# Will this change to a Trainium2 kernel pass its check?

The kernel runs 3 model parts in a row (ditl, mixerb, mamba370) on the 8 cores of one Trainium2 chip. It is written with Tile and Bass and kept as a source tree under src/, which a build step joins into one file. The check builds it, runs it in the instruction-level simulator with the race detector on, and compares the outputs with a reference. The source before the change passes.

## The change

~~~diff
--- a/src/ditl/loads.py
+++ b/src/ditl/loads.py
@@ -7,8 +7,8 @@
     for load in (
         (sb("d.condb"), [(sb("d.condb")[:], ins["ditl_cond"][:, :].rearrange("o (p f) -> (o p) f", f=1))]),
         tile(0),
+        tile(1),
         (sb("d.wmod01"), [(sb("d.wmod01")[:], wmod[:, 0:4])]),
-        tile(1),
         tile(2),
         tile(3),
     ):
@@ -18,10 +18,8 @@
         (rows[0:1, :], ctx.row("ditl_b_q")),
         (rows[1:2, :], ctx.row("ditl_b_k")),
         (rows[2:10, :], ctx.rows("ditl_b_up")),
-    ]), (sb("d.bmodb"), [
-        (sb("d.bmodb")[:, 0:2], ins["ditl_b_mod"][0:2048].rearrange("(v p k) -> p v k", v=2, k=8)),
-        (sb("d.bmodb")[:, 2:4], ins["ditl_b_mod"][3072:5120].rearrange("(v k p) -> p v k", v=2, p=128)),
-    ])])
+        (rows[10:26, :], ins["ditl_b_mod"][3072:5120].rearrange("(o p) -> o p", p=128)),
+    ]), (sb("d.bmodb"), [(sb("d.bmodb")[:], ins["ditl_b_mod"][0:2048].rearrange("(v p k) -> p v k", v=2, k=8))])])
     burst([(sb("d.w" + n), [(sb("d.w" + n)[:], ins["ditl_w_" + n][:, :].rearrange("(p k) f -> p k f", k=8))]) for n in ("q", "k", "v")])
     bmod = ins["ditl_b_mod"][:].rearrange("(o v p) -> o v p", o=1, p=1024)
     burst([
--- a/src/ditl/mod.py
+++ b/src/ditl/mod.py
@@ -15,10 +15,11 @@
     return ctx.exchange.gather(
         ctx.sb("d.modg")[0:8, 2048 * c : 2048 * c + 2048], ctx.sb("d.modrow")[0:128:32, c, :], "R g f -> S R (g f)")
 def bias(ctx):
-    nc, raw, cols = ctx.nc, ctx.sb("d.bmodb"), ctx.sb("d.bmodc")
-    for v in range(2):
-        nc.vector.tensor_copy(cols[:, 2 * v], raw[:, 2 * v])
-        nc.vector.tensor_single_scalar(cols[:, 2 * v + 1], raw[:, 2 * v + 1], 1.0, OP.add)
+    nc, cols, vec = ctx.nc, ctx.sb("d.bmodc"), ctx.sb("d.vec.cols")
+    nc.vector.tensor_copy(cols[:, 0], ctx.sb("d.bmodb")[:, 0])
+    nc.vector.tensor_single_scalar(cols[:, 1], ctx.sb("d.bmodb")[:, 1], 1.0, OP.add)
+    nc.gpsimd.tensor_copy(cols[:, 2], vec[:, 10:18])
+    nc.gpsimd.tensor_single_scalar(cols[:, 3], vec[:, 18:26], 1.0, OP.add)
 def columns(ctx, bank, dst, second):
     nc, sb = ctx.nc, ctx.sb
     b = ctx.bank(bank, (P, 2, 8), F32, "modc")
--- a/src/ditl/plan.py
+++ b/src/ditl/plan.py
@@ -3,7 +3,7 @@
 from src.common.types import BF16, F32, P
 def regions():
     r = Region
-    return vectors.regions("d.vec", 10, "start", "d.norm", "d.ffn") + [
+    return vectors.regions("d.vec", 26, "start", "d.norm", "d.ffn") + [
         *(r(f"d.in{m}", (P, 1024), BF16, "start", "d.norm") for m in range(4)),
         r("d.condb", (P, 1), BF16, "start", "start"),
         r("d.cond", (P, 2), F32, "start", "start"),
@@ -13,7 +13,7 @@
         r("d.modrow", (P, 3, 512), BF16, "start", "d.attn"),
         r("d.modg", (8, 6144), BF16, "start", "d.ffn"),
         r("d.bmod", (1, 2, 1024), BF16, "start", "d.ffn"),
-        r("d.bmodb", (P, 4, 8), BF16, "start", "d.norm"),
+        r("d.bmodb", (P, 2, 8), BF16, "start", "d.norm"),
         r("d.bmodc", (P, 4, 8), F32, "d.norm", "d.attn"),
         r("d.mod01", (P, 16), F32, "d.norm", "d.norm"),
         r("d.mod34", (P, 16), F32, "d.attn", "d.proj"),
--- a/src/ditl/scores.py
+++ b/src/ditl/scores.py
@@ -10,10 +10,7 @@
         warm.fill(ctx, fill)
         nmax = sb("d.nmax")[:, 4 * h + m : 4 * h + m + 1]
         nc.vector.tensor_reduce(nmax, bank[:], AX.X, OP.max, negate=True)
-        if h == 0:
-            nc.scalar.activation(sb("d.dmax")[:, h, m], sb("c.ident")[:], ACT.Copy, scale=nmax)
-        else:
-            nc.gpsimd.tensor_single_scalar(sb("d.dmax")[:, h, m], sb("c.ident")[:], nmax, OP.mult)
+        nc.gpsimd.tensor_single_scalar(sb("d.dmax")[:, h, m], sb("c.ident")[:], nmax, OP.mult)
 def exponentials(ctx, h):
     nc, sb = ctx.nc, ctx.sb
     for n in range(4):
--- a/src/mamba370/loads.py
+++ b/src/mamba370/loads.py
@@ -11,8 +11,10 @@
         pieces.append((rows[8 + 4 * f : 12 + 4 * f, :], taps[:, 2048 + 128 * f : 2176 + 128 * f]))
     cols = [(sb("s.hcolb")[0:P:32, i : i + 1], ins["mamba370_" + n][:].rearrange("(p o) -> p o", o=1)) for i, n in enumerate(("dt_bias", "a_log"))]
     return [(rows, pieces), (sb("s.skip4"), [(sb("s.skip4")[:], ctx.row("mamba370_skip"))]), (sb("s.hcolb"), cols)]
+def out(ctx):
+    ctx.stream.burst([(ctx.sb("s.wo"), [(ctx.sb("s.wo")[:], ctx.tiles(ctx.ins["mamba370_w_o"][:, :]))])])
 def weights(ctx, hold=None):
-    ins, sb, w = ctx.ins, ctx.sb, ctx.sb("s.w")
+    ins, w = ctx.ins, ctx.sb("s.w")
     pid = ctx.stream.pid(ctx.nc.sync)
     ctx.stream.burst([
         (w, [
@@ -21,6 +23,5 @@
             (w[:, :, PUT:GATE], ctx.tiles(ins["mamba370_w_u"][:, 2048:2304])),
             (w[:, :, GATE:DT], ctx.tiles(ins["mamba370_w_z"][:, :])),
         ]),
-        (sb("s.wo"), [(sb("s.wo")[:], ctx.tiles(ins["mamba370_w_o"][:, :]))]),
     ], hold=hold)
 
--- a/src/mamba370/plan.py
+++ b/src/mamba370/plan.py
@@ -6,11 +6,11 @@
     r = Region
     return vectors.regions("s.vec", 26, EARLY, "d.out", "s.proj") + [
         r("s.w", (P, 8, 776), BF16, SINCE, "s.scan"),
-        r("s.wo", (P, 2, 1024), BF16, SINCE, "s.out"),
-        r("s.skip4", (1, 4), BF16, EARLY, "d.out"),
-        r("s.skiprow", (1, 256), BF16, EARLY, "d.out"),
+        r("s.wo", (P, 2, 1024), BF16, "d.ffn", "s.out"),
+        r("s.skip4", (1, 4), BF16, EARLY, "m.tok0"),
+        r("s.skiprow", (1, 256), BF16, EARLY, "m.tok0"),
         r("s.skip", (P, 2), F32, EARLY, "s.scan"),
-        r("s.hcolb", (P, 2), BF16, EARLY, "d.out"),
+        r("s.hcolb", (P, 2), BF16, EARLY, "m.tok0"),
         r("s.hcol", (P, 4), F32, EARLY, "s.scan"),
         r("s.wdt", (P, 8, P), BF16, EARLY, "s.scan"),
         r("s.diag", (P, 16, P), BF16, EARLY, "s.scan"),
--- a/src/mamba370/prep.py
+++ b/src/mamba370/prep.py
@@ -1,4 +1,3 @@
-from src.common import vectors
 from src.common.types import ACT, F32, OP, P
 from src.mamba370.config import DT
 def weights(ctx):
@@ -10,28 +9,29 @@
         nc.vector.tensor_tensor(w[:, k, 0 : DT + 4], w[:, k, 0 : DT + 4], w[:, 6 + k, 0 : DT + 4], OP.add)
         nc.vector.tensor_single_scalar(wo[:, k], wo[:, k], vec[:, 24 + k : 25 + k], OP.mult)
     nc.vector.tensor_copy(sb("s.wdt")[:, :, 0:P:32], w[:, :, DT : DT + 4])
+def constants(ctx):
+    nc, sb, neg = ctx.nc, ctx.sb, ctx.sb("s.neg")
+    nc.gpsimd.memset(sb("s.hcolb")[:], 0.0)
+    nc.gpsimd.memset(neg[:], 0.0)
+    nc.gpsimd.affine_select(out=neg[:], in_=neg[:], pattern=[[1, P]], compare_op=OP.is_ge, fill=-1e30, base=0, channel_multiplier=-1)
+    nc.gpsimd.memset(sb("s.minus")[:], -1.0)
+    nc.gpsimd.memset(sb("s.onesf")[:], 1.0)
+    nc.gpsimd.memset(sb("s.u")[:, :, 0:4], 0.0)
+    nc.gpsimd.memset(sb("s.wdt")[:], 0.0)
 def taps(ctx):
     nc, sb = ctx.nc, ctx.sb
     for i in range(16):
         nc.gpsimd.tensor_scalar(sb("s.diag")[:, i], sb("c.ident")[:], sb("s.vec.cols")[:, i : i + 1], 0.5, OP.mult, OP.mult)
-    nc.gpsimd.memset(sb("s.u")[:, :, 0:4], 0.0)
-    nc.gpsimd.memset(sb("s.wdt")[:], 0.0)
-def heads(ctx, bank):
+def heads(ctx):
     nc, sb = ctx.nc, ctx.sb
-    vectors.columns(ctx, "s.vec", bank)
-    neg, hcol, skip = sb("s.neg"), sb("s.hcol"), sb("s.skiprow")
-    nc.gpsimd.memset(neg[:], 0.0)
-    nc.gpsimd.affine_select(out=neg[:], in_=neg[:], pattern=[[1, P]], compare_op=OP.is_ge, fill=-1e30, base=0, channel_multiplier=-1)
+    nc.scalar.activation(sb("s.hcol")[:, 2:3], sb("s.hcolb")[:, 1:2], ACT.Exp)
+    nc.vector.tensor_copy(sb("s.hcol")[:, 0:1], sb("s.hcolb")[:, 0:1])
     nc.vector.tensor_copy(sb("s.eye")[:], sb("c.ident")[:, 0:P:32])
-    nc.vector.memset(sb("s.minus")[:], -1.0)
-    nc.vector.memset(sb("s.onesf")[:], 1.0)
-    nc.vector.memset(hcol[:], 0.0)
-    for h in range(4):
-        nc.vector.tensor_copy(hcol[32 * h : 32 * h + 1, 0:2], sb("s.hcolb")[32 * h : 32 * h + 1, :])
-    nc.scalar.activation(hcol[:, 2:3], hcol[:, 1:2], ACT.Exp)
-    nc.vector.tensor_copy(skip[:].rearrange("p (h e) -> p h e", e=64), sb("s.skip4")[:].unsqueeze(2).to_broadcast([1, 4, 64]))
+def skip(ctx, bank):
+    nc, sb, row = ctx.nc, ctx.sb, ctx.sb("s.skiprow")
+    nc.vector.tensor_copy(row[:].rearrange("p (h e) -> p h e", e=64), sb("s.skip4")[:].unsqueeze(2).to_broadcast([1, 4, 64]))
     b = ctx.bank(bank, (P, 2), F32, "skip")
     for f in range(2):
-        nc.tensor.matmul(b[:, f : f + 1], skip[:, 128 * f : 128 * f + 128], sb("c.ones")[0:1, 0:1], start=True, stop=True)
+        nc.tensor.matmul(b[:, f : f + 1], row[:, 128 * f : 128 * f + 128], sb("c.ones")[0:1, 0:1], start=True, stop=True)
     nc.vector.tensor_copy(sb("s.skip")[:], b[:])
 
--- a/src/mamba370/proj.py
+++ b/src/mamba370/proj.py
@@ -1,6 +1,6 @@
 from src.common.types import ACT, F32, OP, P
 from src.mamba370.config import GATE
-U_BANKS, CONV_BANKS, Z_BANK = {2: 1, 3: 2, 0: 3, 1: 1}, {2: 4, 3: 5, 0: 4, 1: 5}, 6
+U_BANKS, CONV_BANKS, Z_BANK = {2: 1, 3: 2, 0: 3, 1: 4}, {2: 5, 3: 6, 0: 4, 1: 5}, 6
 def moving(ctx, k):
     return ctx.sb("s.nG")[:, :, k, :].rearrange("p r (a i) -> p a r i", a=2)
 def multiply(ctx, out, weights):
--- a/src/mamba370/scan.py
+++ b/src/mamba370/scan.py
@@ -1,5 +1,5 @@
 from src.common.types import ACT, BF16, F32, OP, P
-RUN_BANKS, LINK_BANK, V_BANK, MIX_BANKS = (0, 1, 2, 3), 4, 5, (6, 4)
+RUN_BANKS, LINK_BANK, V_BANK, MIX_BANKS = (0, 1, 2, 3), 4, 5, (4, 5)
 def exponents(ctx):
     nc, sb = ctx.nc, ctx.sb
     run, neg, minus = sb("s.runT"), sb("s.neg"), sb("s.minus")
--- a/src/mixerb/plan.py
+++ b/src/mixerb/plan.py
@@ -2,8 +2,8 @@
 from src.common.arena import Region
 from src.common.types import BF16, F32, P
 from src.mixerb.config import BLOCKS, COLS
-SMALL, SINCE = "start", "d.ffn"
-DOWN_SINCE = {0: "d.ffn", 1: "d.ffn"}
+SMALL = "start"
+UP_SINCE, DOWN_SINCE = {0: "start", 1: "d.ffn"}, {0: "d.proj", 1: "d.ffn"}
 def regions():
     r = Region
     out = [
@@ -16,14 +16,14 @@
         out += [
             r(f"m.g{n}", (P, COLS), BF16, SMALL, tok),
             r(f"m.b{n}", (P, COLS), BF16, SMALL, tok),
-            r(f"m.wtu{n}", (P, 2, 384), BF16, SINCE, tok),
-            r(f"m.wtd{n}", (P, 3, P), BF16, SINCE, tok),
+            r(f"m.wtu{n}", (P, 2, 384), BF16, UP_SINCE[n], tok),
+            r(f"m.wtd{n}", (P, 3, P), BF16, UP_SINCE[n], tok),
             r(f"m.btd{n}", (1, P), BF16, SMALL, tok),
-            r(f"m.wup{n}", (P, 6, 768), BF16, SINCE, ch),
+            r(f"m.wup{n}", (P, 6, 768), BF16, UP_SINCE[n], ch),
             r(f"m.wdn{n}", (P, 6, 768), BF16, DOWN_SINCE[n], ch),
             r(f"m.bdn{n}", (1, 768), BF16, SMALL, ch),
             r(f"m.bc{n}", (P, 6), BF16, SMALL, "m.tok0"),
-            r(f"m.bup{n}", (P, 6), F32, SINCE, ch),
+            r(f"m.bup{n}", (P, 6), F32, "d.ffn", ch),
             r(f"m.st{n}", (P, 2, 6), F32, tok, ch),
             r(f"m.mv{n}", (P, 4), F32, tok, tok),
             r(f"m.mw{n}", (P, 4), F32, tok, ch),
--- a/src/schedule.py
+++ b/src/schedule.py
@@ -27,6 +27,7 @@
     ditl_loads.first(ctx)
     nc.scalar.preload_act_table(ACT.Exp)
     consts.build(ctx)
+    mamba_prep.constants(ctx)
     fold.build(ctx)
     mod.silu(ctx)
     ex.open([sb("d.modg")])
@@ -35,7 +36,8 @@
     ditl_loads.proj(ctx)
     ditl_loads.up(ctx)
     ctx.stream.burst(mamba_loads.small(ctx) + mixer_loads.small(ctx, 0) + mixer_loads.small(ctx, 1))
-    warm.fill(ctx, 16)
+    mixer_loads.up(ctx, 0)
+    warm.fill(ctx, 14)
     norm_in.stats(ctx)
     norm_in.normalize(ctx)
     vectors.columns(ctx, "d.vec", 2)
@@ -43,10 +45,14 @@
     mod.columns(ctx, 1, sb("d.mod01"), 0)
     warm.fill(ctx, 4)
     project = qkv.Project(ctx)
+    ex.open([sb("d.modg")])
     for k in range(8):
         norm_in.transpose(ctx, k)
         if k > 2:
             project.add(k - 3)
+    mod.partial(ctx, 1, 3, nc.scalar.copy)
+    mod.partial(ctx, 2, 4, nc.scalar.copy)
+    ex.arrive(mod.gather(ctx, 1) + mod.gather(ctx, 2), [sb("d.modg")])
     for k in range(5, 8):
         project.add(k)
     project.finish()
@@ -55,11 +61,7 @@
     warm.fill(ctx, 3)
     scores.maxima(ctx, 0, 0)
     scores.maxima(ctx, 1, 0)
-    ex.open([sb("d.modg")])
     scores.exponentials(ctx, 0)
-    mod.partial(ctx, 1, 5, nc.vector.tensor_copy)
-    mod.partial(ctx, 2, 6, nc.vector.tensor_copy)
-    ex.arrive(mod.gather(ctx, 1) + mod.gather(ctx, 2), [sb("d.modg")])
     scores.exponentials(ctx, 1)
     attend.values(ctx, 0)
     ex.open([sb("d.mixG")])
@@ -70,30 +72,32 @@
     mod.state_rows(ctx, 5, sb("d.mod2"))
     mod.columns(ctx, 6, sb("d.mod34"), 1)
     proj.own_rows(ctx, 3)
-    warm.fill(ctx, 5, sb("d.mixT")[:])
+    warm.fill(ctx, 3, sb("d.mixT")[:])
 def ditl_feed_forward(ctx):
     nc, sb, ex = ctx.nc, ctx.sb, ctx.exchange
     ditl_loads.down(ctx, proj.project(ctx))
+    mixer_loads.down(ctx, 0)
     norm_mid.normalize(ctx)
     ex.open([sb("d.h2G")])
     warm.fill(ctx, 4)
     norm_mid.send(ctx)
     warm.fill(ctx, 1, sb("d.n2S")[:, 7].rearrange("p k t -> p (k t)"))
     mod.all_rows(ctx, (3, 4), sb("d.mod5"))
-    mamba_prep.heads(ctx, 6)
+    vectors.columns(ctx, "s.vec", 6)
+    mamba_prep.heads(ctx)
     nc.scalar.preload_act_table(ACT.Gelu_apprx_tanh)
-    warm.fill(ctx, 8)
+    warm.fill(ctx, 5)
     begun = up.up(ctx)
     ditl_out.fold(ctx)
     mamba_prep.taps(ctx)
-    mixer_loads.up(ctx, 0, begun)
-    mixer_loads.down(ctx, 0)
-    mixer_loads.up(ctx, 1)
+    mixer_loads.up(ctx, 1, begun)
+    mixer_loads.down(ctx, 1)
+    mamba_loads.out(ctx)
     ex.open([sb("d.partG")])
     down.down(ctx)
     mixer_prep.turn(ctx, 0, 6)
     mixer_prep.fold(ctx, 0, 6)
-    warm.fill(ctx, 4)
+    warm.fill(ctx, 3)
     ex.open([sb("m.xG0"), sb("m.hG0"), sb("d.y0G")], sems=3)
     ditl_out.finish(ctx)
 def mixer(ctx):
@@ -110,15 +114,15 @@
             ex.arrive(ditl_out.send(ctx, 2), [sb("d.y0G")], sem=2)
             mixer_prep.turn(ctx, 1, 4)
             mixer_prep.fold(ctx, 1, 4)
+            mamba_prep.skip(ctx, 4)
         else:
             mamba_prep.weights(ctx)
-        warm.fill(ctx, 11, h[:])
+        warm.fill(ctx, 5, h[:])
         begun = token.up(ctx, n)
         banks = token.down(ctx, n)
         channel.normalize(ctx, n, banks)
         if n == 0:
-            mixer_loads.down(ctx, 1, begun)
-            mamba_loads.weights(ctx)
+            mamba_loads.weights(ctx, begun)
         else:
             ditl_out.store(ctx)
         warm.fill(ctx, 8)
@@ -141,33 +145,34 @@
     ex.arrive(mamba_norm.send(ctx, 0), [sb("s.nG")], block=True)
     channel.fold_rows(ctx, 1, 2)
     ex.arrive(mixer_out.send(ctx, 1), [sb("m.y1G")], sem=1)
-    warm.fill(ctx, 13, sb("s.nT")[:].rearrange("p k t -> p (k t)"))
+    warm.fill(ctx, 6, sb("s.nT")[:].rearrange("p k t -> p (k t)"))
     steps.start(ctx)
     nc.scalar.preload_act_table(ACT.Exp)
     mamba_proj.features(ctx, 2)
     mamba_proj.features(ctx, 3)
+    mamba_proj.conv(ctx, 2)
     steps.run(ctx)
     mamba_proj.features(ctx, 0)
-    mamba_proj.conv(ctx, 2)
     mamba_proj.conv(ctx, 3)
     mamba_proj.features(ctx, 1)
+    exponents = scan.exponents(ctx)
+    steps.columns(ctx)
     mamba_proj.conv(ctx, 0)
-    steps.columns(ctx)
-    exponents = scan.exponents(ctx)
+    scan.fade(ctx, 0, exponents)
     mamba_proj.conv(ctx, 1)
-    scan.fade(ctx, 0, exponents)
+    scan.link(ctx)
     scan.fade(ctx, 1, exponents)
-    scan.link(ctx)
-    mamba_proj.gate(ctx, 0)
     scan.scaled_values(ctx)
     scan.weigh(ctx, 0)
+    mamba_proj.gate(ctx, 0)
     scan.weigh(ctx, 1)
     scan.fade(ctx, 2, exponents)
-    scan.fade(ctx, 3, exponents)
     scan.mix(ctx, 0)
     mamba_proj.gate(ctx, 1)
+    scan.fade(ctx, 3, exponents)
     scan.weigh(ctx, 2)
     scan.weigh(ctx, 3)
+    warm.fill(ctx, 4)
     scan.mix(ctx, 1)
     mixer_out.store(ctx)
     ex.open([sb("s.partG0"), sb("s.partG1")], sems=2)
~~~

## Review

The change moves loads, region lifetimes, PSUM bank numbers, the mod gather and the Mamba preparation. The first question is which files src/ holds and which of them place memory, banks, semaphores and queues.

~~~text
$ wc -l src/*
    1 src/NAME
  206 src/build.py
   48 src/common/arena.py
   16 src/common/consts.py
   16 src/common/context.py
   19 src/common/exchange.py
   32 src/common/fold.py
   18 src/common/norm.py
    5 src/common/order.py
   21 src/common/stream.py
   15 src/common/types.py
   10 src/common/vectors.py
    8 src/common/warm.py
   21 src/ditl/attend.py
   16 src/ditl/config.py
   15 src/ditl/down.py
   46 src/ditl/loads.py
   46 src/ditl/mod.py
   32 src/ditl/norm_in.py
   30 src/ditl/norm_mid.py
   26 src/ditl/out.py
   59 src/ditl/plan.py
   24 src/ditl/proj.py
   25 src/ditl/qkv.py
   23 src/ditl/scores.py
   14 src/ditl/up.py
    5 src/main.py
   13 src/mamba370/config.py
   25 src/mamba370/loads.py
   22 src/mamba370/norm_in.py
   54 src/mamba370/out.py
   45 src/mamba370/plan.py
   36 src/mamba370/prep.py
   25 src/mamba370/proj.py
   46 src/mamba370/scan.py
   25 src/mamba370/steps.py
   53 src/mixerb/channel.py
   12 src/mixerb/config.py
   12 src/mixerb/gather.py
   28 src/mixerb/loads.py
    7 src/mixerb/out.py
   47 src/mixerb/plan.py
   23 src/mixerb/prep.py
   25 src/mixerb/token.py
  178 src/schedule.py
 1473 total
~~~

The listing gave src/common/arena.py for memory, src/common/exchange.py and stream.py for semaphores and queues, and src/schedule.py for order. The question here is in which order the stages run before the change.

~~~text
$ cat -n src/schedule.py | sed -n '1,80p'
1	from contextlib import ExitStack
2	from src.common import arena, consts, fold, vectors, warm
3	from src.common.context import Ctx
4	from src.common.types import ACT, ENG
5	from src.ditl import attend, config as ditl_config, down, loads as ditl_loads, mod, norm_in, norm_mid, out as ditl_out, plan as ditl_plan, proj, qkv, scores, up
6	from src.mamba370 import config as mamba_config, loads as mamba_loads, norm_in as mamba_norm, out as mamba_out, plan as mamba_plan
7	from src.mamba370 import prep as mamba_prep, proj as mamba_proj, scan, steps
8	from src.mixerb import channel, config as mixer_config, gather, loads as mixer_loads, out as mixer_out, plan as mixer_plan, prep as mixer_prep, token
9	STAGES = ["start", "d.norm", "d.qkv", "d.attn", "d.proj", "d.ffn", "d.out", "m.tok0", "m.ch0", "m.tok1", "m.ch1", "s.proj", "s.scan", "s.out"]
10	def shard_spec():
11	    return {**ditl_config.SPEC, **mixer_config.SPEC, **mamba_config.SPEC}
12	def run(tc, ins, outs):
13	    with ExitStack() as stack:
14	        sbuf, psum = arena.open_pools(stack, tc)
15	        last = STAGES[-1]
16	        regions = consts.regions(last) + fold.regions(last) + ditl_plan.regions() + mixer_plan.regions() + mamba_plan.regions()
17	        ctx = Ctx(tc, ins, outs, arena.Arena(sbuf, psum, regions, STAGES))
18	        stack.enter_context(tc.manual_schedule(engines={ENG.PE, ENG.Activation, ENG.DVE, ENG.Pool, ENG.SP}))
19	        ditl_start(ctx)
20	        ditl_attention(ctx)
21	        ditl_feed_forward(ctx)
22	        mamba(ctx, mixer(ctx))
23	        ctx.exchange.close()
24	def ditl_start(ctx):
25	    nc, sb, ex = ctx.nc, ctx.sb, ctx.exchange
26	    ctx.stream.pid(nc.vector)
27	    ditl_loads.first(ctx)
28	    nc.scalar.preload_act_table(ACT.Exp)
29	    consts.build(ctx)
30	    fold.build(ctx)
31	    mod.silu(ctx)
32	    ex.open([sb("d.modg")])
33	    mod.partial(ctx, 0, 0, nc.scalar.copy)
34	    ex.arrive(mod.gather(ctx, 0), [sb("d.modg")])
35	    ditl_loads.proj(ctx)
36	    ditl_loads.up(ctx)
37	    ctx.stream.burst(mamba_loads.small(ctx) + mixer_loads.small(ctx, 0) + mixer_loads.small(ctx, 1))
38	    warm.fill(ctx, 16)
39	    norm_in.stats(ctx)
40	    norm_in.normalize(ctx)
41	    vectors.columns(ctx, "d.vec", 2)
42	    mod.bias(ctx)
43	    mod.columns(ctx, 1, sb("d.mod01"), 0)
44	    warm.fill(ctx, 4)
45	    project = qkv.Project(ctx)
46	    for k in range(8):
47	        norm_in.transpose(ctx, k)
48	        if k > 2:
49	            project.add(k - 3)
50	    for k in range(5, 8):
51	        project.add(k)
52	    project.finish()
53	def ditl_attention(ctx):
54	    nc, sb, ex = ctx.nc, ctx.sb, ctx.exchange
55	    warm.fill(ctx, 3)
56	    scores.maxima(ctx, 0, 0)
57	    scores.maxima(ctx, 1, 0)
58	    ex.open([sb("d.modg")])
59	    scores.exponentials(ctx, 0)
60	    mod.partial(ctx, 1, 5, nc.vector.tensor_copy)
61	    mod.partial(ctx, 2, 6, nc.vector.tensor_copy)
62	    ex.arrive(mod.gather(ctx, 1) + mod.gather(ctx, 2), [sb("d.modg")])
63	    scores.exponentials(ctx, 1)
64	    attend.values(ctx, 0)
65	    ex.open([sb("d.mixG")])
66	    attend.values(ctx, 1)
67	    attend.turn(ctx)
68	    attend.send(ctx)
69	    mixer_prep.select(ctx)
70	    mod.state_rows(ctx, 5, sb("d.mod2"))
71	    mod.columns(ctx, 6, sb("d.mod34"), 1)
72	    proj.own_rows(ctx, 3)
73	    warm.fill(ctx, 5, sb("d.mixT")[:])
74	def ditl_feed_forward(ctx):
75	    nc, sb, ex = ctx.nc, ctx.sb, ctx.exchange
76	    ditl_loads.down(ctx, proj.project(ctx))
77	    norm_mid.normalize(ctx)
78	    ex.open([sb("d.h2G")])
79	    warm.fill(ctx, 4)
80	    norm_mid.send(ctx)
~~~

The listing gave 48 lines for src/common/arena.py. The question here is how regions receive addresses.

~~~text
$ cat -n src/common/arena.py | sed -n '1,48p'
1	from src.common.types import F32, P, PSUM, size_of
2	LIMIT = 207 * 1024
3	BANK = 2048
4	class Region:
5	    def __init__(self, name, shape, dtype, first, last):
6	        self.name, self.shape, self.dtype, self.first, self.last = name, list(shape), dtype, first, last
7	        n = size_of(dtype)
8	        for d in shape[1:]:
9	            n *= d
10	        self.bytes = (n + 63) // 64 * 64
11	        self.offset = None
12	def pack(regions, stages):
13	    index = {s: i for i, s in enumerate(stages)}
14	    placed, top = [], 0
15	    for r in sorted(regions, key=lambda r: -r.bytes):
16	        a, b = index[r.first], index[r.last]
17	        assert a <= b, r.name
18	        busy = sorted((q.offset, q.offset + q.bytes) for q in placed if index[q.first] <= b and a <= index[q.last])
19	        at = 0
20	        for lo, hi in busy:
21	            if at + r.bytes <= lo:
22	                break
23	            at = max(at, hi)
24	        r.offset = at
25	        placed.append(r)
26	        top = max(top, at + r.bytes)
27	    assert top <= LIMIT, f"the plan needs {top} bytes of SBUF"
28	    return top
29	class Arena:
30	    def __init__(self, sbuf, psum, regions, stages):
31	        self.sbuf, self.psum = sbuf, psum
32	        self.used = pack(regions, stages)
33	        self.regions = {r.name: r for r in regions}
34	        assert len(self.regions) == len(regions), "two regions with one name"
35	        self.tiles, self.count = {}, 0
36	    def __getitem__(self, name):
37	        if name not in self.tiles:
38	            r = self.regions[name]
39	            self.tiles[name] = self.sbuf.tile(r.shape, r.dtype, name=name.replace(".", "_"), tag=name, offset=r.offset)
40	        return self.tiles[name]
41	    def bank(self, index, shape=(P, 512), dtype=F32, name="bank"):
42	        self.count += 1
43	        tag = f"{name}{self.count}"
44	        return self.psum.tile(list(shape), dtype, name=tag, tag=tag, offset=index * BANK)
45	def open_pools(stack, tc):
46	    sbuf = stack.enter_context(tc.tile_pool(name="arena", bufs=1))
47	    psum = stack.enter_context(tc.tile_pool(name="banks", bufs=1, space=PSUM))
48	    return sbuf, psum
~~~

The function pack (lines 12-28), which Arena calls at line 32, places regions by declared stage names and tiles are made on first use; bank() makes a new PSUM tile at index times 2048 bytes. Hazard one is the weight streams: the question is which queue stream.burst uses, what it waits on and what hold means.

~~~text
$ cat -n src/common/stream.py | sed -n '1,21p'
1	from concourse import mybir
2	RING = 12
3	class Stream:
4	    def __init__(self, tc):
5	        self.tc, self.nc, self.turn, self.ids = tc, tc.nc, 0, {}
6	        self.ring = [tc.alloc_semaphore(f"stream{i}") for i in range(RING)]
7	    def pid(self, engine):
8	        if engine not in self.ids:
9	            self.ids[engine] = engine.partition_id()
10	        return self.ids[engine]
11	    def burst(self, loads, queue=None, hold=None):
12	        queue, sem = queue or self.nc.sync, self.ring[self.turn % RING]
13	        self.turn += 1
14	        pieces = [piece for _, some in loads for piece in some]
15	        done = {(sem, 16 * len(pieces)): [tile[:] for tile, _ in loads]}
16	        with self.tc.tile_critical(name=f"burst{self.turn}", done=done) as section:
17	            for out, in_ in pieces:
18	                queue.dma_start(out=out, in_=in_).then_inc(sem, 16)
19	        if hold is not None:
20	            info = mybir.DependencyInfo(mybir.DependencyClass.Sync, mybir.DependencyReason.DATA)
21	            self.tc.add_manual_dep(section, hold.ins.name, info, reason="hold the stream")
~~~

Beside stream.py, the question for src/ditl/loads.py is the order in which wmod25, bmodb, the rows of d.vec and the projection weights are loaded.

~~~text
$ cat -n src/ditl/loads.py | sed -n '1,46p'
1	from concourse import bass
2	def first(ctx):
3	    ins, sb, burst = ctx.ins, ctx.sb, ctx.stream.burst
4	    x = ins["ditl_x"]
5	    wmod = ins["ditl_w_mod"][:, :].rearrange("p (c f) -> p c f", f=512)
6	    tile = lambda m: (sb(f"d.in{m}"), [(sb(f"d.in{m}")[:], x[128 * m : 128 * m + 128, :])])
7	    for load in (
8	        (sb("d.condb"), [(sb("d.condb")[:], ins["ditl_cond"][:, :].rearrange("o (p f) -> (o p) f", f=1))]),
9	        tile(0),
10	        (sb("d.wmod01"), [(sb("d.wmod01")[:], wmod[:, 0:4])]),
11	        tile(1),
12	        tile(2),
13	        tile(3),
14	    ):
15	        burst([load])
16	    rows = sb("d.vec.rows")
17	    burst([(rows, [
18	        (rows[0:1, :], ctx.row("ditl_b_q")),
19	        (rows[1:2, :], ctx.row("ditl_b_k")),
20	        (rows[2:10, :], ctx.rows("ditl_b_up")),
21	    ]), (sb("d.bmodb"), [
22	        (sb("d.bmodb")[:, 0:2], ins["ditl_b_mod"][0:2048].rearrange("(v p k) -> p v k", v=2, k=8)),
23	        (sb("d.bmodb")[:, 2:4], ins["ditl_b_mod"][3072:5120].rearrange("(v k p) -> p v k", v=2, p=128)),
24	    ])])
25	    burst([(sb("d.w" + n), [(sb("d.w" + n)[:], ins["ditl_w_" + n][:, :].rearrange("(p k) f -> p k f", k=8))]) for n in ("q", "k", "v")])
26	    bmod = ins["ditl_b_mod"][:].rearrange("(o v p) -> o v p", o=1, p=1024)
27	    burst([
28	        (sb("d.bv"), [(sb("d.bv")[:], ctx.row("ditl_b_v"))]),
29	        (sb("d.bmod"), [(sb("d.bmod")[:, i], bmod[:, 2 + 3 * i]) for i in range(2)]),
30	    ])
31	    burst([(sb("d.wmod25"), [(sb("d.wmod25")[:], wmod[:, 4:12])])])
32	    ctx.stream.pid(ctx.nc.sync)
33	def proj(ctx):
34	    ins, sb = ctx.ins, ctx.sb
35	    own = ins["ditl_x"][:, :].rearrange("(a r) d -> a r d", a=4)
36	    pid = ctx.stream.pid(ctx.nc.sync)
37	    ctx.stream.burst([(sb("d.wo"), [(sb("d.wo")[:], ctx.tiles(ins["ditl_w_o"][:, :]))])])
38	    ctx.stream.burst([
39	        (sb("d.rows"), [(sb("d.rows")[:], own[:, bass.ds(pid * 16, 16), :])]),
40	        (sb("d.bo"), [(sb("d.bo")[:], ctx.row("ditl_b_o"))]),
41	        (sb("d.bdn"), [(sb("d.bdn")[:], ctx.row("ditl_b_down"))]),
42	    ])
43	def up(ctx):
44	    ctx.stream.burst([(ctx.sb("d.wup"), [(ctx.sb("d.wup")[:], ctx.tiles(ctx.ins["ditl_w_up"][:, :]))])])
45	def down(ctx, hold):
46	    ctx.stream.burst([(ctx.sb("d.wdn"), [(ctx.sb("d.wdn")[:], ctx.tiles(ctx.ins["ditl_w_down"][:, :]))])], hold=hold)
~~~

stream.py has 12 ring semaphores (line 2), and each burst declares one done count (line 15). By schedule order, with bursts counted from 0, the changed burst 14, mixer_loads.up 0, takes the semaphore of burst 2, d.in1. The question is which docs page states the rule for done semaphores that a later tile_critical raises again.

~~~text
$ grep -rnE 'done=|`done`|same semaphore|semaphore again' docs
(library or docs, not printed)
~~~

The grep pointed to docs/trainium-docs/programming-models/02-tile.md lines 135-160 on shared done semaphores. The question is whether lines 133-162 make a later section wait for the earlier section's count.

~~~text
$ cat -n docs/trainium-docs/programming-models/02-tile.md | sed -n '133,164p'
(library or docs, not printed)
~~~

02-tile.md lines 147-157 showed that counts on a shared done semaphore are taken from section entry and that a core's own later increment waits for the count of the section before it, so the reuse by burst 14 cannot meet the wait of d.in1. The question is now which banks scan.py keeps live, in the reordered scan.

~~~text
$ cat -n src/mamba370/scan.py | sed -n '1,46p'
1	from src.common.types import ACT, BF16, F32, OP, P
2	RUN_BANKS, LINK_BANK, V_BANK, MIX_BANKS = (0, 1, 2, 3), 4, 5, (6, 4)
3	def exponents(ctx):
4	    nc, sb = ctx.nc, ctx.sb
5	    run, neg, minus = sb("s.runT"), sb("s.neg"), sb("s.minus")
6	    banks = [ctx.bank(b, (P, 384), F32, "runb") for b in RUN_BANKS]
7	    for at, src, masked in ((slice(0, 256), slice(0, 256), slice(0, 128)), (slice(256, 384), slice(128, 256), slice(256, 384))):
8	        for h, bank in enumerate(banks):
9	            row = slice(32 * h, 32 * h + 1)
10	            nc.tensor.matmul(bank[:, at], minus[row, :], run[row, src], start=True, stop=False)
11	        for bank in banks:
12	            nc.tensor.matmul(bank[:, masked], sb("c.ident")[:], neg[:], start=False, stop=True)
13	    return banks
14	def fade(ctx, h, banks):
15	    for a, at in ((0, slice(0, 256)), (1, slice(256, 384))):
16	        ctx.nc.scalar.activation(ctx.sb("s.fade")[:, h, at], banks[h][:, at], ACT.Exp, bias=ctx.sb("s.col")[:, a, 4 + h : 5 + h])
17	def link(ctx):
18	    nc, sb = ctx.nc, ctx.sb
19	    put, get = sb("s.uT")[:, 2], sb("s.uT")[:, 3]
20	    bank = ctx.bank(LINK_BANK, (P, 384), F32, "link")
21	    nc.tensor.matmul(bank[:, 0:256], put[:, 0:128], get, start=True, stop=True)
22	    nc.tensor.matmul(bank[:, 256:384], put[:, 128:256], get[:, 128:256], start=True, stop=True)
23	    nc.vector.tensor_copy(sb("s.link")[:], bank[:])
24	def scaled_values(ctx):
25	    nc, sb = ctx.nc, ctx.sb
26	    bank = ctx.bank(V_BANK, (P, 2, 256), BF16, "vT")
27	    for a in range(2):
28	        for f in range(2):
29	            nc.tensor.transpose(bank[:, a, 128 * f : 128 * f + 128], sb("s.uT")[:, f, 128 * a : 128 * a + 128], sb("c.ident")[:])
30	    split = lambda ap: ap.rearrange("p t (h e) -> p t h e", e=64)
31	    nc.vector.tensor_tensor(split(sb("s.vd")[:]), split(bank[:]), sb("s.col")[:, :, 0:4].unsqueeze(3).to_broadcast([P, 2, 4, 64]), OP.mult)
32	def weigh(ctx, h):
33	    fade = ctx.sb("s.fade")[:, h]
34	    ctx.nc.vector.tensor_tensor(fade, fade, ctx.sb("s.link")[:], OP.mult)
35	def mix(ctx, f):
36	    nc, sb = ctx.nc, ctx.sb
37	    fades, vd = sb("s.fade"), sb("s.vd")
38	    bank = ctx.bank(MIX_BANKS[f], (P, 256), F32, "mix")
39	    for q in range(2):
40	        h, e = 2 * f + q, slice(64 * q, 64 * q + 64)
41	        src = slice(64 * h, 64 * h + 64)
42	        nc.tensor.matmul(bank[e, :], vd[:, 0, src], fades[:, h, 0:256], start=True, stop=False)
43	        nc.tensor.matmul(bank[e, 128:256], vd[:, 1, src], fades[:, h, 256:384], start=False, stop=True)
44	    nc.vector.scalar_tensor_tensor(sb("s.mix")[:, f], sb("s.uT")[:, f], sb("s.skip")[:, f : f + 1], bank[:], OP.mult, OP.add)
45	    nc.vector.scalar_tensor_tensor(sb("s.gm")[:, f], sb("s.gate")[:, f], 0.5, sb("s.mix")[:, f], OP.mult, OP.mult)
46	    nc.scalar.activation(sb("s.gm2")[:, f], sb("s.gm")[:, f], ACT.Square)
~~~

For src/mamba370/steps.py the question is which banks start, run and columns use, and whether any line reads s.hcol column 1, which the changed heads leaves unwritten.

~~~text
$ cat -n src/mamba370/steps.py | sed -n '1,25p'
1	from src.common.types import ACT, F32, OP, P
2	from src.mamba370.proj import multiply
3	BANK = 0
4	def start(ctx):
5	    nc, sb = ctx.nc, ctx.sb
6	    t, hcol = sb("s.tmp"), sb("s.hcol")
7	    bank = ctx.bank(BANK, (P, 256), F32, "dt")
8	    multiply(ctx, bank[:], sb("s.wdt"))
9	    nc.scalar.activation(t[:, 0], bank[:], ACT.Abs, bias=hcol[:, 0:1])
10	    nc.scalar.activation(t[:, 1], t[:, 0], ACT.Exp, scale=-1.0)
11	    nc.scalar.activation(t[:, 2], t[:, 1], ACT.Ln, bias=1.0)
12	    nc.vector.tensor_scalar(t[:, 3], bank[:], hcol[:, 0:1], 0.0, OP.add, OP.max)
13	def run(ctx):
14	    nc, sb = ctx.nc, ctx.sb
15	    dt, t = sb("s.dtT"), sb("s.tmp")
16	    nc.vector.tensor_tensor(dt[:], t[:, 3], t[:, 2], OP.add)
17	    nc.vector.tensor_single_scalar(t[:, 0], dt[:], sb("s.hcol")[:, 2:3], OP.mult)
18	    nc.vector.tensor_tensor_scan(sb("s.runT")[:], sb("s.onesf")[:], t[:, 0], 0.0, OP.mult, OP.add)
19	def columns(ctx):
20	    nc, sb = ctx.nc, ctx.sb
21	    bank = ctx.bank(BANK, (P, 2, 8), F32, "col")
22	    for a in range(2):
23	        for i, src in enumerate((sb("s.dtT"), sb("s.runT"))):
24	            nc.tensor.matmul(bank[:, a, 4 * i : 4 * i + 4], src[:, 128 * a : 128 * a + 128], sb("s.eye")[:], start=True, stop=True)
25	    nc.vector.tensor_copy(sb("s.col")[:], bank[:])
~~~

steps.columns takes bank 0 (steps.py 3, 21) and scan.exponents holds bank 0 for fade (scan.py 2, 6, 16), whose bias is s.col; the change puts columns between them. Column 1 of s.hcol was not read in steps.py. The question is what docs say about a tile placed by offset over a live one.

~~~text
$ grep -rnE 'offset=|overlap.*tile|released|release of' docs/trainium-docs/programming-models/02-tile.md
(library or docs, not printed)
~~~

The grep pointed to 02-tile.md lines 48-65: a tile's first write waits for the last use of tiles written earlier on its bytes, which opposes fade 0 reading s.col. The question is what the neighbouring lines say happens when such waits form a cycle, a refusal or a stale read.

~~~text
$ cat -n docs/trainium-docs/programming-models/02-tile.md | sed -n '44,68p'
(library or docs, not printed)
~~~

Line 62 gives a compile stop with a deadlock message for a single instruction whose input tile and output tile lie on shared bytes; lines 44-65 did not name a cycle over three instructions. The question is how the docs describe that stop for a cycle of several instructions.

~~~text
$ grep -rnE '[Dd]eadlock' docs/trainium-docs/programming-models/02-tile.md
(library or docs, not printed)
~~~

Line 206 of 02-tile.md answered only in part: under a manual schedule, the compile stops as a deadlock where a needed pool slot can be freed by nothing but a later instruction of the same engine. It does not describe a cycle across engines. What remains is whether the check meets the bank 0 cycle.

## Verdict

1. The change moves loads, region stages, the second d.modg gather and Mamba preparation, changes PSUM banks and reorders the scan.
2. Stream semaphores: burst 14 now reuses the semaphore of d.in1. Tile counts from section entry and holds the core's own later increment until the count before it is reached, so this closes.
3. s.hcol: steps.py 9, 12 and 17 read columns 0 and 2, which heads still writes. Closed.
4. Heaviest risk: steps.columns uses bank 0 (steps.py 3, 21). It ran before scan.exponents; now it runs after it and before scan.fade 0. exponents holds bank 0 as its first tile (scan.py 2, 6). The matmul of columns must wait for the last use of that tile, the activation of fade 0 (scan.py 16). That activation needs s.col, which the tensor_copy of columns writes (steps.py 25) from that matmul.
5. Matmul, copy and activation wait on each other for ever; the build likely finds the cycle.

Forecast: deadlock.

## The check

~~~text
tile_stack_ditl_mixerb_mamba370.py: 42 modules, 1307 lines
E   concourse.bass_interp.DeadlockException: Deadlock detected!
E   Tile col135_1650 (needed by I-1651, InstMatmult from src/mamba370/steps.py:24) is waiting for a slot of tag 'col135' (without tag= or offset=, a tile's tag is its name) of pool 'banks' (bufs=1); live tiles on the bytes of that tag's free slots: runb131_1630.
E   If tiles on the same bytes must be live at the same time, give one of them other bytes, for example with offset= or a larger ring window.
Core 0 deadlocked waiting for tile slot col135_1650 (space=PSUM, bytes=262144, tag=Some("col135_banks_98")) in I-1651
(cores stuck: [0]; every core's waits and its program are in check.log)
1 failed
~~~

## Finding the cause

The message answered the question: col135, needed by the matmul of steps.py 24, waits for its bytes on bank 0, where runb131 is live, as forecast. The question is at which lines of the changed src/schedule.py exponents, columns, conv and fade now stand, and whether each appears once.

~~~text
$ grep -rnE 'exponents|steps\.|mamba_proj\.(conv|features)|scan\.fade' src/schedule.py
149:    steps.start(ctx)
151:    mamba_proj.features(ctx, 2)
152:    mamba_proj.features(ctx, 3)
153:    mamba_proj.conv(ctx, 2)
154:    steps.run(ctx)
155:    mamba_proj.features(ctx, 0)
156:    mamba_proj.conv(ctx, 3)
157:    mamba_proj.features(ctx, 1)
158:    exponents = scan.exponents(ctx)
159:    steps.columns(ctx)
160:    mamba_proj.conv(ctx, 0)
161:    scan.fade(ctx, 0, exponents)
162:    mamba_proj.conv(ctx, 1)
164:    scan.fade(ctx, 1, exponents)
169:    scan.fade(ctx, 2, exponents)
172:    scan.fade(ctx, 3, exponents)
~~~

The grep showed exponents at line 158 and columns at line 159 of src/schedule.py, before fade 0 at line 161, so the bank 0 cycle stands there and each call appears once. The question for this run is whether restoring columns before exponents lets the build and the check finish.

The message names tile col135 of src/mamba370/steps.py line 24, which waits for its bytes in pool banks while runb131 is live there. Both take bank 0: steps.py line 3 sets BANK to 0, and scan.py line 2 gives bank 0 to the first run bank. The change put scan.exponents at line 158 of src/schedule.py ahead of steps.columns at line 159. The matmul of columns therefore waits for the last use of runb131, which is the activation of scan.fade 0 at schedule line 161. That activation takes s.col as its bias (scan.py line 16), and s.col is written by the tensor_copy at steps.py line 25 from the bank that the matmul fills. The three instructions wait on each other.

~~~diff
--- a/src/schedule.py
+++ b/src/schedule.py
@@ -155,8 +155,8 @@
     mamba_proj.features(ctx, 0)
     mamba_proj.conv(ctx, 3)
     mamba_proj.features(ctx, 1)
+    steps.columns(ctx)
     exponents = scan.exponents(ctx)
-    steps.columns(ctx)
     mamba_proj.conv(ctx, 0)
     scan.fade(ctx, 0, exponents)
     mamba_proj.conv(ctx, 1)
~~~

The build likely orders bank 0 as dt, col and then the run bank, so the deadlock disappears. Both calls stay ahead of conv 0, as the change intended. The simulator run then likely passes; the earlier d.modg collective, whose handshake was not read, is the remaining doubt.

~~~text
tile_stack_ditl_mixerb_mamba370.py: 42 modules, 1307 lines
Relative error of output 0 in the simulator: 2.565e-03
Relative error of output 1 in the simulator: 4.797e-03
Relative error of output 2 in the simulator: 6.528e-03
1 passed
~~~

The fix was run again with one part left out at a time (lines of the changed kernel):
- src/schedule.py:158: needed; without it: E   AssertionError: Releasing unallocated Tile BassTileRelease(name='I-2211', opcode='TileRelease', engine=EngineType.SP, debug=OpDebugInfo(op_name=None, tensorizer_id=None, filename='
- src/schedule.py:159: needed; without it: E   concourse.bass_interp.DeadlockException: Deadlock detected!

## Why

In the changed src/schedule.py, scan.exponents stood ahead of steps.columns, with scan.fade 0 after both. The first runb tile of exponents and the col tile of columns both lie on PSUM bank 0 (src/mamba370/scan.py lines 2 and 6, steps.py lines 3 and 21). The matmul at steps.py line 24 needs those bytes, which runb holds until fade 0 has read it. But fade 0 takes s.col as its bias, and the copy at steps.py line 25 fills s.col from that matmul's bank. Tile's scheduler stopped the build with col135 waiting while runb131 was live. Swapping the two calls alone gave 1 passed; leaving the later columns call in place as well deadlocked.

In these versions, columns, then exponents, then fade 0 held on the shared bank 0, while a columns call between exponents and fade 0 deadlocked.

Read before the verdict: src/schedule.py:1-80, src/common/arena.py:1-48, src/common/stream.py:1-21, src/ditl/loads.py:1-46, docs/trainium-docs/programming-models/02-tile.md:133-164, src/mamba370/scan.py:1-46, src/mamba370/steps.py:1-25, docs/trainium-docs/programming-models/02-tile.md:44-68.
